# Will this change to a Trainium2 kernel pass its check?

The kernel runs 3 model parts in a row (switch, bloom560, glmedge) on the 8 cores of one Trainium2 chip. It is written with Tile and Bass and kept as a source tree under src/, which a build step joins into one file. The check builds it, runs it in the instruction-level simulator with the race detector on, and compares the outputs with a reference. The source before the change passes.

## The change

~~~diff
--- a/src/bloom560/outproj.py
+++ b/src/bloom560/outproj.py
@@ -17,8 +17,7 @@
     for lo, hi in HALVES:
         for r in range(8):
             last = nc.tensor.matmul(a.ps[:, lo:hi], a.got2[:, r, :], a.wo2[:, r, lo:hi], start=False, stop=r == 7, skip_group_check=True)
-            if r == 7 or not ticks:
-                ticks.append(k.pe(last))
+        ticks.append(k.pe(last))
     return ticks
 def norm(k, ticks):
     nc, a, pe, v, s, dve, act = k.nc, k.a, k.pe, k.nc.vector, k.nc.scalar, k.dve, k.act
--- a/src/bloom560/sections.py
+++ b/src/bloom560/sections.py
@@ -2,7 +2,8 @@
 from src.common.kernel import ACTF
 from src.common.norm import LN_EXP
 from src.common.order import finished, section
-from src.common.warm import after, touch, warm
+from src.common.stream import rest
+from src.common.warm import touch, warm
 from src.glmedge import front as glm_front
 from src.glmedge import load as glm_load
 from src.glmedge import mlp as glm_mlp
@@ -25,18 +26,18 @@
         pe="ps ident vrows wraw2 ba2 wext2 bx2 wqkv2 zall2_0 zall2_1 vt2 qa2 qb2 k2 p2 pt2 v2 nat2 zeros",
         act="ps zeros bias2 qa2 vt2 v2 s2 negm2 p2 pt2",
         dve="ps cols bias2 qb2 k2 alibi2 negm2 s2 pt2 rec2 nat2 mix2",
-        pool="strip3 zall2_1 seen",
+        pool="strip3",
     ):
         glm_front.constants(k)
         touch(k, pe="wqkv2", act="qa2 vt2 v2 p2", dve="k2 qb2 s2 mix2")
         biases = prepare.biases(k)
         warm(k, 3, 9)
-        after(k, k.nc.sync, "zall2_1")
-        load.load_up(k, (3, 4, 5, 6))
+        rest(k, "z2t")
+        load.load_up(k, (6,))
         k.dve.wait(k.nc.sync, biases)
         load.load_up(k, (2, 7))
         load.load_row_biases(k)
-        load.load_down(k, range(3))
+        load.load_down(k, range(5))
         attention.attention(k, biases)
 def feed(k):
     nc = k.nc
@@ -48,13 +49,12 @@
     ):
         gain = glm_load.load_gain(k)
         touch(k, pe="wo2 wu2_0 wu2_3 wu2_6 wu2_2 wu2_7 wd2_0 wd2_1", act="hid2", dve="z3 h3t")
+        rest(k, "mix2")
+        late = load.load_down(k, range(5, 8))
+        loaded = glm_load.load_gate_up(k) | {"g": gain}
         outproj.begin(k)
         warm(k, 2, 7)
-        arrived, *ticks = outproj.project(k)
-        k.pe.wait(nc.sync, arrived)
-        late = load.load_down(k, range(3, 8))
-        k.pe.wait(nc.sync, ticks[1])
-        loaded = glm_load.load_gate_up(k) | {"g": gain}
+        ticks = outproj.project(k)
         ready = outproj.norm(k, ticks)
         glm_front.own_rows(k)
         finished(k, k.dve, "own3")
--- a/src/common/constants.py
+++ b/src/common/constants.py
@@ -14,7 +14,6 @@
     ("ones", [128], BF),
     ("zeros", [512], BF),
     ("same16", [16], BF),
-    ("seen", [2], BF),
     ("side", [4], F32),
     ("sides", [2], F32),
 )
--- a/src/common/exchange.py
+++ b/src/common/exchange.py
@@ -26,22 +26,21 @@
             cc.wait_entry_barrier(synchronizes=[])
             masks = [get_cc_xor_peer_info(arm.logical ^ r, r, node_id_4=arm.node_id_4).peer_dma_mask for r in range(1, 8)]
             cc.wait_inc(cc.sems[0], sum(mask.bit_count() for mask in masks), acquire=[every])
-def rows_to_rank0(k, tile, every, out):
-    sync, n = k.nc.sync, tile.shape[1]
-    through_hbm = every is None
-    every = k.nc.dram_tensor(f"{tile.display_name}_all", [8, 128, n], BF) if through_hbm else every
-    rows = out[:, :].rearrange("(b r j) f -> b j r f", b=4, r=8)
-    own = lambda: sync.dma_start(out=rows[:, :, 0, :], in_=tile[:])
-    if through_hbm:
-        own()
-    def store(blocks):
-        if 0 in blocks and not through_hbm:
-            own()
+class Rows:
+    def __init__(self, k, tile, every, out):
+        self.k, self.tile, self.through_hbm = k, tile, every is None
+        self.every = k.nc.dram_tensor(f"{tile.name}_all", [8, 128, tile.shape[1]], BF) if self.through_hbm else every
+        self.rows = out[:, :].rearrange("(b r j) f -> b j r f", b=4, r=8)
+    def own(self):
+        self.k.nc.sync.dma_start(out=self.rows[:, :, 0, :], in_=self.tile[:])
+    def send(self):
+        every, hbm = self.every, self.through_hbm
+        to_rank0(self.k, self.tile[:], every[:, :, :], (lambda rank: every[rank, :, :]) if hbm else (lambda rank: every[:, rank, :]))
+    def store(self, blocks):
         for b in blocks:
-            part = every[1:, 32 * b : 32 * b + 32, :].rearrange("r j f -> j r f") if through_hbm else every[32 * b : 32 * b + 32, 1:, :]
-            sync.dma_start(out=rows[b, :, 1:, :], in_=part)
-    to_rank0(k, tile[:], every[:, :, :], (lambda rank: every[rank, :, :]) if through_hbm else (lambda rank: every[:, rank, :]))
-    return store
+            rows = slice(32 * b, 32 * b + 32)
+            part = self.every[1:, rows, :].rearrange("r j f -> j r f") if self.through_hbm else self.every[rows, 1:, :]
+            self.k.nc.sync.dma_start(out=self.rows[b, :, 1:, :], in_=part)
 def blocks_to_rank0(k, tile, every, out):
     k.nc.sync.dma_start(out=out[0:16, :], in_=tile[0:16, :])
     to_rank0(k, tile[0:16, :], every[:, :], lambda rank: every[16 * rank : 16 * rank + 16, :])
--- a/src/common/stream.py
+++ b/src/common/stream.py
@@ -19,4 +19,6 @@
 def landed(engine, *tickets):
     for sem, count in tickets:
         engine.wait_ge(sem, count)
+def rest(k, name):
+    k.stream.load(getattr(k.a, name), k.a.first_column(name)[0:1, :], k.ins["bloom560_b_o"][0:1].unsqueeze(0))
 
--- a/src/common/warm.py
+++ b/src/common/warm.py
@@ -12,7 +12,4 @@
             last = eng.activation(column(name), k.a.zeros[:, 0:1], ACTF.Copy) if eng is nc.scalar else eng.memset(column(name), 0.0)
         if names:
             c.wait(eng, c(last))
-def after(k, engine, name):
-    g = k.nc.gpsimd
-    k.pool.wait(engine, k.pool(g.tensor_copy(k.a.seen[0:1, 0:1], k.a.first_column(name)[0:1, :])))
 
--- a/src/glmedge/sections.py
+++ b/src/glmedge/sections.py
@@ -9,7 +9,7 @@
         dve="ps gate3 hid3 part3",
     ):
         k.nc.scalar.preload_act_table_set("silu_and_others")
-        touch(k, pe="w3g wd3 own3 y1b", act="x4 gate3 part3")
+        touch(k, pe="w3g own3 y1b", act="x4 gate3 part3")
         mlp.residual(k)
         warm(k, 3, 11)
         turned = mlp.turn(k)
--- a/src/schedule.py
+++ b/src/schedule.py
@@ -1,11 +1,12 @@
 from src.bloom560 import sections as bloom
-from src.common.exchange import blocks_to_rank0, exchange, on_rank0, rows_to_rank0
+from src.common.exchange import Rows, blocks_to_rank0, exchange, on_rank0
 from src.glmedge import sections as glm
 from src.switch import sections as switch
 from src.switch.fallback import fallback, read_flag
 HEADS, ROWS = "R p S t -> S p R t", "R (S j) a f -> S (R j) a f"
 def run(k):
     a = k.a
+    y0, y1 = Rows(k, a.y0b, None, k.outs[0]), Rows(k, a.y1b, a.y1all, k.outs[1])
     with k.tc.manual_schedule():
         switch.attend(k)
         exchange(k, [(a.got1[:], a.mix1[:])], rearrange=HEADS)
@@ -19,15 +20,16 @@
         halves = enumerate((a.zall2_0, a.zall2_1))
         exchange(k, [(out[:].rearrange("p r k t -> p r (k t)"), a.z2t[:, c, :, :].rearrange("p k t -> p (k t)")) for c, out in halves], repeat="R p f -> S p R f")
         bloom.attend(k)
+        y0.own()
         exchange(k, [(a.got2[:], a.mix2[:])], rearrange=HEADS)
-        store_y0 = rows_to_rank0(k, a.y0b, None, k.outs[0])
+        y0.send()
         bloom.feed(k)
         exchange(k, [(a.x4n[:], a.z4[1:32:2, :])], repeat="R j f -> S (R j) f")
-        store_y1 = rows_to_rank0(k, a.y1b, a.y1all, k.outs[1])
+        y1.send()
         glm.feed(k)
-        on_rank0(k, lambda: (store_y0(range(4)), store_y1(range(2))))
+        on_rank0(k, lambda: (y0.store(range(4)), y1.own(), y1.store(range(2))))
         exchange(k, [(a.parts3[:], a.part3[:])], rearrange="R (S j) f -> S (R j) f", sizes=dict(j=16))
         glm.finish(k)
-        on_rank0(k, lambda: store_y1(range(2, 4)))
+        on_rank0(k, lambda: y1.store(range(2, 4)))
         blocks_to_rank0(k, a.y2b, a.y2all, k.outs[2])
 
--- a/src/switch/sections.py
+++ b/src/switch/sections.py
@@ -3,7 +3,7 @@
 from src.common import columns, constants
 from src.common.norm import LN_EXP
 from src.common.order import finished, section
-from src.common.stream import landed
+from src.common.stream import landed, rest
 from src.common.warm import touch, warm
 from src.switch import attention, experts, front, load, outproj, qkv, route
 def attend(k):
@@ -99,6 +99,8 @@
         constants.build_rows(k)
         k.dve(k.nc.vector.tensor_copy(a.gm1f[:], a.gm1[:]))
         outproj.begin(k)
+        rest(k, "mix1")
+        bloom_load.load_up(k, (0, 1))
         touch(k, pe="wo1", act="sent", dve="h1", bank=6)
         ticks = outproj.project(k)
         outproj.select(k, ticks)
@@ -117,13 +119,12 @@
         touch(k, pe="compact", act="hc relu1", dve="hid1")
         warm(k, 5, 2)
         tail = k.pool(nc.gpsimd.memset(a.hid1[:, :, experts.SLOTS :], 0.0))
-        arrived = k.pe.n + 1
+        rest(k, "sent")
+        got_down = load.load_expert(k, "down")
+        bloom_load.load_out_projection(k)
+        bloom_load.load_up(k, (3, 4, 5))
         ready = experts.compaction(k)
         warm(k, 5, 3)
-        k.pe.wait(nc.sync, arrived)
-        got_down = load.load_expert(k, "down")
-        bloom_load.load_out_projection(k)
-        bloom_load.load_up(k, (0, 1))
         aside = prepare.alongside(k)
         hid = experts.gate_up(k, ready, aside)
         for _ in aside:
~~~

## Review

The diff adds rest(k, name), which loads one value of bloom560_b_o into first_column of z2t, mix2, mix1 and sent. It also drops wd3 from a touch. Where are first_column and the tiles z2t, mix1, mix2, sent, seen, wd3 and wd2 named or placed in src/?

~~~text
$ grep -rnE 'first_column|z2t|mix1|mix2|"sent|\.sent|seen|wd3|wd2|wu2' src
src/bloom560/sections.py:14:        act="ps zeros y0b mv2 z2t",
src/bloom560/sections.py:17:        touch(k, pe="comb", act="z2t", dve="y0b z2")
src/bloom560/sections.py:20:        finished(k, k.dve, "z2t", "ps")
src/bloom560/sections.py:27:        dve="ps cols bias2 qb2 k2 alibi2 negm2 s2 pt2 rec2 nat2 mix2",
src/bloom560/sections.py:28:        pool="strip3 zall2_1 seen",
src/bloom560/sections.py:31:        touch(k, pe="wqkv2", act="qa2 vt2 v2 p2", dve="k2 qb2 s2 mix2")
src/bloom560/sections.py:45:        pe="ps zeros ones brow2 ident y0b got2 wo2 z3 h3t hid2 y1b " + " ".join(f"wd2_{i}" for i in range(8)),
src/bloom560/sections.py:50:        touch(k, pe="wo2 wu2_0 wu2_3 wu2_6 wu2_2 wu2_7 wd2_0 wd2_1", act="hid2", dve="z3 h3t")
src/bloom560/sections.py:62:        finished(k, k.pe, *(f"wu2_{i}" for i in range(8)))
src/bloom560/mlp.py:16:                w = getattr(a, f"wu2_{t}")
src/bloom560/mlp.py:32:            w = getattr(a, f"wd2_{m // 4}")
src/bloom560/front.py:23:        out = a.z2t[:, :, 3 * i : 3 * i + 3, :].rearrange("p c k j -> p k c j")
src/bloom560/plan.py:3:    **{f"wd2_{c}": (WD2 + 8192 * c, [4, 1024], BF) for c in range(8)},
src/bloom560/plan.py:4:    **{f"wu2_{c}": (WU2 + 8192 * c, [4096], BF) for c in range(8)},
src/bloom560/plan.py:12:        ("y0b", [768], BF), ("z2", [768], BF), ("z2t", [2, 6, 64], BF), ("qa2", [1024], BF), ("qb2", [1024], BF), ("k2", [1024], BF),
src/bloom560/plan.py:15:    **stack(A0 + 22_016, ("zall2_0", [8, 6, 64], BF), ("zall2_1", [8, 6, 64], BF), ("mix2", [8, 128], BF), ("got2", [8, 128], BF)),
src/bloom560/attention.py:33:        out = self.k.a.mix2[64 * (g % 2) : 64 * (g % 2) + 64, :, 64 * (g // 2) : 64 * (g // 2) + 64]
src/bloom560/load.py:28:        tile = getattr(k.a, f"wu2_{c}")
src/bloom560/load.py:32:    tiles = {c: getattr(k.a, f"wd2_{c}") for c in chunks}
src/switch/experts.py:10:            last = chain(nc, outs[t], ((a.sent_in[:, h, t::KT], a.compact[:, h, 0:SLOTS]) for h in range(2)))
src/switch/sections.py:15:        dve="ps ga1 ga1f x1all junk_v r1 h1t side sides k1 qa1 qb1 bias_a bias_b s1 negm1 pt1 rec1 nat1 mix1",
src/switch/sections.py:16:        pool=constants.ALL + " gx2 bx2 wext2 v1 mix1",
src/switch/sections.py:21:        zeros = k.pool(nc.gpsimd.memset(a.mix1[:], 0.0))
src/switch/sections.py:102:        touch(k, pe="wo1", act="sent", dve="h1", bank=6)
src/switch/sections.py:105:        finished(k, k.act, "sent")
src/switch/sections.py:106:        finished(k, k.dve, "sent")
src/switch/plan.py:14:    **stack(A0 + 24_576, ("qa1", [1024], BF), ("k1", [1024], BF), ("v1", [8, 2, 65], BF), ("qb1", [512], BF), ("mix1", [8, 128], BF), ("got1", [8, 128], BF)),
src/switch/plan.py:18:        ("sent_in", [2, 768], BF), ("back_in", [2, 768], BF),
src/switch/plan.py:23:        ("h1", [768], BF), ("sent", [2, 768], BF), ("hc", [6, SLOTS], BF), ("hid1", [12, 192], BF), ("eo", [2, 768], BF),
src/switch/outproj.py:52:        c(s.activation(a.sent[:, h, :], rows, ACTF.Copy, scale=scale) if eng is s else v.tensor_scalar_mul(a.sent[:, h, :], rows, scale))
src/switch/attention.py:47:        mix = self.k.a.mix1
src/schedule.py:11:        exchange(k, [(a.got1[:], a.mix1[:])], rearrange=HEADS)
src/schedule.py:13:        exchange(k, [(a.sent_in[:], a.sent[:])], rearrange=ROWS, sizes=dict(j=16))
src/schedule.py:20:        exchange(k, [(out[:].rearrange("p r k t -> p r (k t)"), a.z2t[:, c, :, :].rearrange("p k t -> p (k t)")) for c, out in halves], repeat="R p f -> S p R f")
src/schedule.py:22:        exchange(k, [(a.got2[:], a.mix2[:])], rearrange=HEADS)
src/common/warm.py:7:    nc, column = k.nc, k.a.first_column
src/common/warm.py:17:    k.pool.wait(engine, k.pool(g.tensor_copy(k.a.seen[0:1, 0:1], k.a.first_column(name)[0:1, :])))
src/common/arena.py:26:    def first_column(self, name):
src/common/order.py:5:        self.seen = {}
src/common/order.py:11:        if tick > self.seen.get(engine, 0):
(54 lines in all)
~~~

The first grep showed plan entries with names and shapes in src/bloom560/plan.py lines 3 to 15 and src/switch/plan.py lines 14 to 23, with the offset bases not yet shown. What are the plan lines of src/bloom560/plan.py, so that the byte ranges of wu2, wd2 and wo2 can be compared?

~~~text
$ grep -rnE 'stack\(|\[.*\], (BF|F32|I32|U)|^[A-Z0-9_, ]+ = |^from|^def |^import' src/bloom560/plan.py
1:from src.common.arena import A0, BF, F32, W0, WD2, WO2, WQ2, WU2, stack
2:PLAN = {
3:    **{f"wd2_{c}": (WD2 + 8192 * c, [4, 1024], BF) for c in range(8)},
4:    **{f"wu2_{c}": (WU2 + 8192 * c, [4096], BF) for c in range(8)},
5:    **stack(WO2, ("wo2", [8, 1024], BF)),
6:    **stack(WQ2, ("wraw2", [3, 6, 128], BF), ("wqkv2", [6, 3, 128], BF), end=A0),
7:    **stack(WU2 + 16_384, ("wext2", [3, 6, 128], BF), end=WU2 + 21_504),
8:    **stack(W0 + 40_960, ("s2", [2, 1024], F32), ("p2", [2, 1024], BF), ("pt2", [2, 1024], BF), end=W0 + 57_344),
9:    **stack(W0 + 57_344, ("alibi2", [2, 1024], F32), end=WU2),
10:    **stack(
12:        ("y0b", [768], BF), ("z2", [768], BF), ("z2t", [2, 6, 64], BF), ("qa2", [1024], BF), ("qb2", [1024], BF), ("k2", [1024], BF),
13:        ("vt2", [1024], BF), ("v2", [8, 2, 65], BF), ("nat2", [4, 64], BF), end=A0 + 22_016,
15:    **stack(A0 + 22_016, ("zall2_0", [8, 6, 64], BF), ("zall2_1", [8, 6, 64], BF), ("mix2", [8, 128], BF), ("got2", [8, 128], BF)),
16:    **stack(A0 + 22_016, ("hid2", [32, 128], BF), ("h3t", [8, 128], BF), ("z3", [1024], BF)),
17:    **stack(A0 + 38_944, ("y1b", [1024], BF), ("brow2", [2, 1024], BF), end=A0 + 45_088),
18:    **stack(
20:        ("slope2", [2], BF), ("ga2", [6], BF), ("ba2", [6], BF), ("gx2", [6], BF), ("bx2", [6], BF), ("ga2f", [6], F32), ("gx2f", [6], F32),
21:        ("gm2", [8], BF), ("bm2", [8], BF), ("gm2f", [8], F32), ("bm2f", [8], F32), ("negm2", [16], F32), ("rec2", [8], F32), ("bias2", [4], F32), ("st2", [4, 6], F32), ("mv2", [2], F32), ("shift2", [1], F32), end=A0 + 48_160,
~~~

The grep gave nearly all of src/bloom560/plan.py: wd2_c lies at WD2 + 8192c, wu2_c at WU2 + 8192c, zall2_0, zall2_1, mix2 and got2 are stacked from A0 + 22_016, and z2t is in a stack whose limit is A0 + 22_016; the values of the bases were not shown. What do WD2, WU2, WO2, W0 and A0 equal in src/common/arena.py, the module line 1 imports, and what does first_column return?

~~~text
$ cat -n src/common/arena.py | sed -n '1,60p'
1	from concourse import mybir
2	BF, F32, I32 = mybir.dt.bfloat16, mybir.dt.float32, mybir.dt.int32
3	SIZE = {BF: 2, F32: 4, I32: 4}
4	BYTES = 210_944
5	W0 = 0
6	WD2, WU2, WO2, WQ2 = 0, 65_536, 131_072, 147_456
7	A0 = 158_208
8	C0 = 206_848
9	def nbytes(free, dtype):
10	    n = SIZE[dtype]
11	    for x in free:
12	        n *= x
13	    return n
14	class Arena:
15	    def __init__(self, tc, *plans):
16	        nc = tc.nc
17	        nc.alloc_sbuf_tensor("arena", [128, BYTES], mybir.dt.uint8)
18	        base = nc.sbuf_base - BYTES
19	        self.plan = {}
20	        for plan in plans:
21	            for name, (offset, free, dtype) in plan.items():
22	                assert name not in self.plan and offset % 32 == 0 and offset + nbytes(free, dtype) <= BYTES, name
23	                self.plan[name] = (offset, free, dtype)
24	                setattr(self, name, nc.alloc_sbuf_tensor_at(name, [128, *free], dtype, offset=base + offset))
25	        self.ps = nc.alloc_psum_tensor("ps", [128, 4096], F32)
26	    def first_column(self, name):
27	        column = getattr(self, name)[:]
28	        while len(column.shape) > 2:
29	            column = column[:, 0]
30	        return column[:, 0:1]
31	    def bank(self, b, n=1, dtype=F32):
32	        view = self.ps[:, 512 * b : 512 * (b + n)]
33	        return view if dtype == F32 else view.bitcast(dtype)
34	def stack(base, *items, end=BYTES):
35	    plan, at = {}, base
36	    for name, free, dtype in items:
37	        plan[name] = (at, free, dtype)
38	        at += -(-nbytes(free, dtype) // 32) * 32
39	    assert at <= end, (items[-1][0], at, end)
40	    return plan
~~~

Lines 5 to 7 answer the base question: WD2 is 0, WU2 65_536, WO2 131_072, A0 158_208; first_column takes the first element per partition. So wd2_5 shares bytes 40_960 to 49_151 with s2, wd2_7 with alibi2. Which tiles of src/switch/plan.py, found by the first grep, share bytes with wu2_0 to wu2_6?

~~~text
$ cat -n src/switch/plan.py | sed -n '1,40p'
1	from src.common.arena import A0, BF, F32, I32, WD2, WU2, stack
2	from src.switch.config import SLOTS
3	E0 = WD2
4	N0 = WU2 + 37_376
5	PLAN = {
6	    **stack(E0, ("w_e_gate", [6, 1536], BF), ("w_e_up", [6, 1536], BF), ("w_e_down", [12, 768], BF), end=WU2),
7	    **stack(N0, ("w_raw", [3, 6, 192], BF)),
8	    **stack(N0 + 11_520, ("wo1", [8, 768], BF), end=WU2 + 65_536),
9	    **stack(WU2 + 28_672, ("xo", [768], BF)),
10	    **stack(WU2 + 30_720, ("bias_a", [1920], BF), ("bias_b", [1408], BF), end=N0),
11	    **stack(A0, ("x1all", [8, 768], BF), ("h1t", [6, 1024], BF)),
12	    **stack(A0, ("s1", [2, 1024], F32), ("p1", [2, 1024], BF), ("nat1", [4, 64], BF)),
13	    **stack(WU2 + 24_576, ("pt1", [2, 1024], BF)),
14	    **stack(A0 + 24_576, ("qa1", [1024], BF), ("k1", [1024], BF), ("v1", [8, 2, 65], BF), ("qb1", [512], BF), ("mix1", [8, 128], BF), ("got1", [8, 128], BF)),
15	    **stack(
16	        A0 + 35_872,
17	        ("sel", [2, 128], BF), ("comb", [2, 128], BF), ("compact", [2, 256], BF), ("expand", [2, 2, 128], BF),
18	        ("sent_in", [2, 768], BF), ("back_in", [2, 768], BF),
19	    ),
20	    **stack(WU2 + 21_504, ("junk_v", [768], BF), ("junk_s", [768], BF)),
21	    **stack(
22	        A0,
23	        ("h1", [768], BF), ("sent", [2, 768], BF), ("hc", [6, SLOTS], BF), ("hid1", [12, 192], BF), ("eo", [2, 768], BF),
24	        ("back", [2, 768], BF), ("relu1", [2, SLOTS], F32), end=A0 + 22_016,
25	    ),
26	    **stack(
27	        A0 + 48_160,
28	        ("r1", [8], F32), ("negm1", [12], F32), ("rec1", [4], F32), ("rr", [8], F32), ("rhl", [2], BF), end=A0 + 48_640,
29	    ),
30	}
31	FALLBACK = stack(
32	    A0 + 18_912,
33	    ("fh", [768], BF), ("ft", [6, 128], BF), ("facc", [768], F32), ("fw", [2, 6, 128], BF), ("fd", [768], BF), ("frelu", [128], F32),
34	    ("fhid", [128], BF), ("fgate", [1], F32), ("fterm", [2, 768], BF), end=A0 + 35_872,
35	)
36	ROUTE = stack(
37	    WU2 + 61_184,
38	    ("count", [256], F32),
39	    ("pos16", [2, 16], F32),
40	    ("row16", [2], F32),
~~~

Lines 6 to 20 show w_e_down at 36_864 to 55_295, over wd2_4 to wd2_6, and wo1 from WU2 + 48_896, so its first 256 bytes lie in wu2_5; nothing there starts at WU2 + 0. Which stacks in src/glmedge are placed on WU2, WD2, W0, WO2 or A0?

~~~text
$ grep -rnE '(stack\(|W0|WD2|WU2|WO2|WQ2|A0 \+|C0|E0|N0).*|\("(zall3|w3[a-z]*|wd3|gate3|part3|parts3|y1all|x4n?|z4|y2b|y2all)",|"wd3|wd3' src/glmedge
src/glmedge/sections.py:7:        pe="ps w3g w3u x4n x4 own3 y1b hid3 wd3 zeros ident",
src/glmedge/sections.py:12:        touch(k, pe="w3g wd3 own3 y1b", act="x4 gate3 part3")
src/glmedge/mlp.py:59:            last = nc.tensor.matmul(a.bank(BANKS[n]), a.hid3[:, m, :], a.wd3[:, m, 512 * n : 512 * n + 512], start=False, stop=m == FT - 1)
src/glmedge/plan.py:1:from src.common.arena import A0, BF, F32, WO2, WU2, stack
src/glmedge/plan.py:3:    **stack(WO2, ("w3g", [2, 8, 768], BF), ("w3u", [2, 8, 768], BF), end=A0 + 22_016),
src/glmedge/plan.py:4:    **stack(WU2, ("wd3", [6, 2048], BF)),
src/glmedge/plan.py:5:    **stack(A0 + 22_016, ("part3", [2048], BF), ("parts3", [2048], BF)),
src/glmedge/plan.py:6:    **stack(A0 + 22_016, ("z4", [1024], BF)),
src/glmedge/plan.py:7:    **stack(WU2 + 24_576, ("y2all", [2048], BF), ("y1all", [8, 1024], BF), ("y2b", [2048], BF)),
src/glmedge/plan.py:8:    **stack(A0 + 30_208, ("hid3", [6, 128], BF), ("gate3", [768], F32), ("x4", [8, 128], BF), ("junk3", [512], BF), end=A0 + 38_400),
src/glmedge/plan.py:9:    **stack(A0 + 45_088, ("x4n", [1024], BF)),
src/glmedge/plan.py:10:    **stack(
src/glmedge/plan.py:11:        A0 + 38_400,
src/glmedge/plan.py:13:        end=A0 + 38_944,
src/glmedge/plan.py:15:    **stack(A0 + 48_160, ("strip3", [240], BF)),
src/glmedge/load.py:13:        k.stream.load(k.a.wd3, k.a.wd3[:, i : i + 2, :], w[:, i : i + 2, :])
~~~

src/glmedge/plan.py line 3 puts w3g and w3u from WO2, over wo2 at 131_072, and line 4 puts wd3 on WU2, over wu2_0 to wu2_2; the changed feed calls load_gate_up before outproj.project. Hazards so far: w3g over unread wo2, w3u over y0b, wd2_5 over s2, wu2_3 and wu2_5 over switch tiles. What does src/glmedge/load.py write, and behind which waits?

~~~text
$ cat -n src/glmedge/load.py | sed -n '1,40p'
1	def load_gain(k):
2	    st, a, g = k.stream, k.a, k.ins["glmedge_g_m"]
3	    return [st.load(a.g3, a.g3[:, h, :], g[1024 * h : 1024 * h + 1024].rearrange("(p k) -> p k", p=128)) for h in range(2)]
4	def load_gate_up(k):
5	    st, a, got = k.stream, k.a, {}
6	    for name, tile in (("gate", a.w3g), ("up", a.w3u)):
7	        w = k.ins[f"glmedge_w_{name}"][:, :].rearrange("(h p k) f -> h p k f", h=2, p=128)
8	        got[name] = [st.load(tile, tile[:, h, :, :], w[h, :, :, :]) for h in range(2)]
9	    return got
10	def load_down(k):
11	    w = k.ins["glmedge_w_down"][:, :].rearrange("(k p) f -> p k f", p=128)
12	    for i in range(0, 6, 2):
13	        k.stream.load(k.a.wd3, k.a.wd3[:, i : i + 2, :], w[:, i : i + 2, :])
~~~

Lines 4 to 9 of src/glmedge/load.py write all four halves of w3g and w3u through stream.load, with no wait of their own. What does the Stream class of src/common/stream.py, which the diff patches, do before a load: does it wait on semaphores?

~~~text
$ grep -rnE '.*' src/common/stream.py
1:RING = 16
2:class Stream:
3:    def __init__(self, tc):
4:        self.queue = tc.nc.sync
5:        self.ring = [tc.alloc_semaphore(f"load{i}") for i in range(RING)]
6:        self.next, self.counts, self.done = 0, [0] * RING, {}
7:    def reset(self):
8:        self.counts, self.done = [0] * RING, {}
9:    def load(self, tensor, out, in_):
10:        i = self.next
11:        self.next = (i + 1) % RING
12:        sem = self.ring[i]
13:        if self.counts[i]:
14:            self.queue.wait_ge(sem, self.counts[i])
15:        self.queue.dma_start(out=out, in_=in_).then_inc(sem, 16)
16:        self.counts[i] += 16
17:        self.done.setdefault((sem, self.counts[i]), []).append(tensor[:])
18:        return sem, self.counts[i]
19:def landed(engine, *tickets):
20:    for sem, count in tickets:
21:        engine.wait_ge(sem, count)
~~~

Lines 9 to 18 show that the one wait load itself issues is on its own ring semaphore, so reuse of the bytes has to be ordered elsewhere. What do section, finished and the engine counters of src/common/order.py, which the first grep pointed to at lines 5 and 11, declare or wait for, and does a section order overlapping tiles?

~~~text
$ cat -n src/common/order.py | sed -n '1,75p'
1	from contextlib import contextmanager
2	class Counter:
3	    def __init__(self, tc, name, engine):
4	        self.sem, self.engine, self.n = tc.alloc_semaphore(name), engine, 0
5	        self.seen = {}
6	    def __call__(self, ins, by=1):
7	        ins.then_inc(self.sem, by)
8	        self.n += by
9	        return self.n
10	    def wait(self, engine, tick):
11	        if tick > self.seen.get(engine, 0):
12	            engine.wait_ge(self.sem, tick)
13	            self.seen[engine] = tick
14	    def reset(self):
15	        self.n, self.seen = 0, {}
16	def finished(k, counter, *names):
17	    k.early.setdefault((counter.sem, counter.n), []).extend(getattr(k.a, x)[:] for x in names)
18	@contextmanager
19	def section(k, name, **uses):
20	    counters = dict(pe=k.pe, act=k.act, dve=k.dve, pool=k.pool)
21	    for c in counters.values():
22	        c.reset()
23	    k.stream.reset()
24	    k.early, done = {}, {}
25	    with k.tc.tile_critical(name=name, done=done):
26	        yield
27	        for which, names in uses.items():
28	            c = counters[which]
29	            assert c.n, (name, which)
30	            done.setdefault((c.sem, c.n), []).extend(getattr(k.a, x)[:] for x in names.split())
31	        for key, tensors in (*k.early.items(), *k.stream.done.items()):
32	            done.setdefault(key, []).extend(tensors)
~~~

Lines 20 to 32 show that a section is one tile_critical block whose tickets are published through done; those lines do not show whether overlapping tiles are ordered inside. The w3g hazard lies in the feed that the diff reorders. Where do src/bloom560/sections.py lines 22 to 66 touch wo2, call project, and wait on the sync queue?

~~~text
$ cat -n src/bloom560/sections.py | sed -n '10,66p'
10	def begin(k):
11	    with section(
12	        k, "bloom_norm",
13	        pe="ps comb back_in ident z2 zeros",
14	        act="ps zeros y0b mv2 z2t",
15	        dve="y0b st2 mv2 z2 qa2 qb2 v2",
16	    ):
17	        touch(k, pe="comb", act="z2t", dve="y0b z2")
18	        k.act.wait(k.nc.scalar, k.act(k.nc.scalar.activation(k.a.y0b[:, 767:768], k.a.zeros[:, 0:1], ACTF.Copy)))
19	        front.norm(k, *combine.combine(k))
20	        finished(k, k.dve, "z2t", "ps")
21	        prepare.pad(k)
22	def attend(k):
23	    with section(
24	        k, "bloom_attention",
25	        pe="ps ident vrows wraw2 ba2 wext2 bx2 wqkv2 zall2_0 zall2_1 vt2 qa2 qb2 k2 p2 pt2 v2 nat2 zeros",
26	        act="ps zeros bias2 qa2 vt2 v2 s2 negm2 p2 pt2",
27	        dve="ps cols bias2 qb2 k2 alibi2 negm2 s2 pt2 rec2 nat2 mix2",
28	        pool="strip3 zall2_1 seen",
29	    ):
30	        glm_front.constants(k)
31	        touch(k, pe="wqkv2", act="qa2 vt2 v2 p2", dve="k2 qb2 s2 mix2")
32	        biases = prepare.biases(k)
33	        warm(k, 3, 9)
34	        after(k, k.nc.sync, "zall2_1")
35	        load.load_up(k, (3, 4, 5, 6))
36	        k.dve.wait(k.nc.sync, biases)
37	        load.load_up(k, (2, 7))
38	        load.load_row_biases(k)
39	        load.load_down(k, range(3))
40	        attention.attention(k, biases)
41	def feed(k):
42	    nc = k.nc
43	    with section(
44	        k, "bloom_mlp",
45	        pe="ps zeros ones brow2 ident y0b got2 wo2 z3 h3t hid2 y1b " + " ".join(f"wd2_{i}" for i in range(8)),
46	        act="ps zeros mv2 shift2 z3 h3t gm2f bm2f hid2 cols r3",
47	        dve="g3 g3f w3u",
48	    ):
49	        gain = glm_load.load_gain(k)
50	        touch(k, pe="wo2 wu2_0 wu2_3 wu2_6 wu2_2 wu2_7 wd2_0 wd2_1", act="hid2", dve="z3 h3t")
51	        outproj.begin(k)
52	        warm(k, 2, 7)
53	        arrived, *ticks = outproj.project(k)
54	        k.pe.wait(nc.sync, arrived)
55	        late = load.load_down(k, range(3, 8))
56	        k.pe.wait(nc.sync, ticks[1])
57	        loaded = glm_load.load_gate_up(k) | {"g": gain}
58	        ready = outproj.norm(k, ticks)
59	        glm_front.own_rows(k)
60	        finished(k, k.dve, "own3")
61	        gelu = mlp.up(k, ready)
62	        finished(k, k.pe, *(f"wu2_{i}" for i in range(8)))
63	        k.pe.wait(nc.sync, k.pe.n)
64	        glm_load.load_down(k)
65	        nc.scalar.preload_act_table_set(LN_EXP)
66	        glm_mlp.fold(k, loaded, "gate", range(8))
~~~

Lines 51 to 57 show the old guard: sync waits for ticks[1] of outproj.project before load_gate_up, and the diff deletes it while wo2 is still to be read. Inside the bloom_mlp section nothing else seen orders it. What do the Tile pages in docs/ say tile_critical tracks between instructions within one block?

~~~text
$ grep -rnE 'tile_critical|[Rr]ace detect|now another|stale read|inside a critical|critical (section|block)' docs
(library or docs, not printed)
~~~

The grep pointed to docs/trainium-docs/programming-models/02-tile.md: line 118 says the body is raw Bass and gains no waits between its own instructions, which leaves w3g over wo2 without a Tile guard. With done=, as section uses, how do lines 118 to 165 describe entry waits and overlapping accesses?

~~~text
$ cat -n docs/trainium-docs/programming-models/02-tile.md | sed -n '116,168p'
(library or docs, not printed)
~~~

Lines 151 to 154 answer it: with done=, Tile holds an instruction of the body until what came earlier on its tensors is complete, and it orders tensors that alloc_sbuf_tensor_at placed on shared bytes under different names in ordinary code and across a section's edges. The order of w3g against wo2 inside bloom_mlp is left to the kernel. Does src/bloom560/outproj.py, whose project the diff patches, read wo2 and y0b on engines after begin, and with which waits?

~~~text
$ cat -n src/bloom560/outproj.py | sed -n '1,45p'
1	from src.bloom560.config import EPS, KT
2	from src.common.arena import BF
3	from src.common.kernel import ACTF, ALU
4	from src.common.warm import warm
5	HALVES = ((0, 512), (512, 1024))
6	def row_bias(k, i, lo, start=False):
7	    return k.nc.tensor.matmul(k.a.ps[:, lo : lo + 512], k.a.ones[0:1, :], k.a.brow2[0:1, i, lo : lo + 512], start=start, stop=False, skip_group_check=True)
8	def begin(k):
9	    nc, a = k.nc, k.a
10	    for lo, _ in HALVES:
11	        row_bias(k, 0, lo, start=True)
12	    for lo, hi, at in ((0, 512, 0), (512, 768, 512), (768, 1024, 0)):
13	        nc.tensor.matmul(a.ps[:, lo:hi], a.ident[:], a.y0b[:, at : at + hi - lo], start=False, stop=False, skip_group_check=True)
14	def project(k):
15	    nc, a = k.nc, k.a
16	    ticks = []
17	    for lo, hi in HALVES:
18	        for r in range(8):
19	            last = nc.tensor.matmul(a.ps[:, lo:hi], a.got2[:, r, :], a.wo2[:, r, lo:hi], start=False, stop=r == 7, skip_group_check=True)
20	            if r == 7 or not ticks:
21	                ticks.append(k.pe(last))
22	    return ticks
23	def norm(k, ticks):
24	    nc, a, pe, v, s, dve, act = k.nc, k.a, k.pe, k.nc.vector, k.nc.scalar, k.dve, k.act
25	    warm(k, 3, 12)
26	    for i, (lo, hi) in enumerate(HALVES):
27	        pe.wait(v, ticks[i])
28	        last = v.bn_stats(out=a.st2[:, i, :], in_=a.ps[:, lo:hi])
29	    dve.wait(v, dve(last))
30	    dve.wait(s, dve(v.bn_aggr(out=a.mv2[:], in_=a.st2[:, 0:2, :])))
31	    act.wait(s, act(s.activation(a.mv2[:, 1:2], a.mv2[:, 1:2], ACTF.Ln, bias=EPS)))
32	    rstd = act(s.activation(a.mv2[:, 1:2], a.mv2[:, 1:2], ACTF.Exp, scale=-0.5))
33	    act.wait(v, rstd)
34	    shift = dve(v.scalar_tensor_tensor(a.shift2[:], a.mv2[:, 0:1], -1.0, a.mv2[:, 1:2], op0=ALU.mult, op1=ALU.mult))
35	    first = dve(v.tensor_scalar(a.z3[:, 0:512], a.ps[:, 0:512], a.mv2[:, 0:1], a.mv2[:, 1:2], op0=ALU.subtract, op1=ALU.mult))
36	    dve.wait(s, shift)
37	    second = act(s.activation(a.z3[:, 512:1024], a.ps[:, 512:1024], ACTF.Identity, bias=a.shift2[:], scale=a.mv2[:, 1:2]))
38	    dve.wait(nc.tensor, first)
39	    act.wait(nc.tensor, second)
40	    ready = {}
41	    for odd, bank, eng in ((0, 2, v), (1, 7, s)):
42	        zt = a.bank(bank, dtype=BF)
43	        for t in range(odd, KT, 2):
44	            last = nc.tensor.transpose(zt[:, 64 * (t - odd) : 64 * (t - odd) + 128], a.z3[:, t::KT], a.ident[:])
45	        pe.wait(eng, pe(last))
~~~

The last result shows project reading wo2 on nc.tensor at line 19 with no wait there on any stream ticket. Old ticks[1] covered the second half's last matmul, and sync waited for it. The patch removes this wait and traces load_gate_up before outproj.project. Wd2_3 ends at 32_768 and wd2_4 at 40_960, where s2 starts; other hazards stay partly unread. Does the check report an unordered pair on wo2 bytes?

## Verdict

1. The change moves load_down(5..7) and load_gate_up in bloom_mlp ahead of outproj.begin and project, removes the sync waits for arrived and ticks[1], and puts rest(k, "mix2") first.
2. w3g starts at WO2 (src/glmedge/plan.py line 3), where wo2 occupies 131_072 to 147_455. Each w3g half takes 8 * 768 * 2 = 12_288 bytes, so both halves overwrite wo2.
3. Before: sync waited for ticks[1], the r == 7 matmul of the second half (src/bloom560/outproj.py lines 17 to 21), the last read of wo2 in project.
4. Now: rest writes one element of mix2, so that load waits for earlier work on mix2, likely the exchange. The one wait that stream.load itself issues is on its own ring semaphore. With done=, Tile holds an instruction of the body until what came earlier on its tensors is complete and orders aliases placed by alloc_sbuf_tensor_at under different names across a section's edges, but it adds no waits between the instructions of a body (02-tile.md lines 118, 151 to 154), and section opens tile_critical with done. Neither begin nor project waits for the loads.
5. Main risk: the w3g DMA and the PE reads of wo2 are unordered in one body, so the race detector likely reports them; values could also be wrong.
6. wd2_3 ends at 32_768 and wd2_4 at 40_960, where s2 begins, so loading them during attention does not touch s2.
7. Still open: w3u over y0b, whose exact offset was not read, is likely a second such pair; the loads of wd2_5 to wd2_7 over s2, p2, pt2 and alibi2, traced behind the rest load of mix2; the loads of wu2_3 to wu2_5 over switch tiles, traced behind that of sent; queue order in exchange was not read.

Forecast: data race.

## The check

~~~text
tile_stack_switch_bloom560_glmedge.py: 40 modules, 1618 lines
E   concourse.bass_interp.WorkerRaceCondition: Worker process crashed during simulation: 1 (exit code 1), 4 (exit code 1), 5 (exit code 1), 6 (exit code 1), 8 (exit code 1)
E   Worker 1 raised bass_rust.RaceCondition: Single-core race (core 0)
E   WRITE(timed_kernel/w3g_236) without proper synchronization with prior op READ(timed_kernel/wo2_193) which is PE instruction #930, but this WRITE is only synchronized with PE instructions through #929. The current op is SDMA packets on HWDGE queue of SP (qSPDynamicHW) engines 0,1,2,3,4,5,6,7,8,9,10,11,12,13,14,15 (#79 on engine 0).
E   Prior Instruction I-2662 :  PE Matmult wait:S[load8]>=64 out=[dt.float32@ps_set+3584:[[4096, 1], [1, 1]]] in=[dt.bfloat16@timed_kernel/zeros_105_set:[[512, 128], [1, 1]], dt.bfloat16@timed_kernel/wo2_193_set:[[8192, 128], [1, 1]]] start_tensor_calc=True stop_tensor_calc=True tile_size=(128, 32) tile_position=(0, 0)  layer=timed_kernel
E   Current Instruction I-2679 :  SP DMACopy wait:S[load14]>=64 out=[dt.bfloat16@timed_kernel/w3g_236_set:[[12288, 128], [1, 6144]]] in=[dt.bfloat16@glmedge_w_gate_set:[[6144, 128], [1, 6144]]] queue=qSPDynamicHW mode=Copy oob_is_err=True cce_op=AluOpType.bypass single_packet=False ant_dge_precooked=True  update:S[load14]+=16 layer=timed_kernel
E   Prior READ AP: PhysicalAccessPattern(ap=[[8192, 128], [1, 1]], offset=0, dtype=dt.bfloat16, dynamic_ap_info=None, memref='timed_kernel/wo2_193', memsetref='timed_kernel/wo2_193_set', shape_register=None, bass_ap=None)
E   Current WRITE AP: PhysicalAccessPattern(ap=[[12288, 128], [1, 6144]], offset=0, dtype=dt.bfloat16, dynamic_ap_info=None, memref='timed_kernel/w3g_236', memsetref='timed_kernel/w3g_236_set', shape_register=None, bass_ap=None)
E   Shadow view of prior READ:1247
E   Shadow view of current WRITE:1266
E   Prior Instruction Traceback:
E     File "test_sim_stack_switch_bloom560_glmedge.py", line 1161, in test_tile_stack_switch_bloom560_glmedge
E       _rtest()
E     File "test_sim_stack_switch_bloom560_glmedge.py", line 867, in test_tile_stack_switch_bloom560_glmedge
E       _ret = tile_stack_switch_bloom560_glmedge_kernel(tc, ins, outs)
E     File "src/main.py:29, in tile_stack_switch_bloom560_glmedge_kernel
E       schedule__run(k)
E     File "src/schedule.py:26, in schedule__run
E       bloom560_sections__feed(k)
E     File "src/bloom560/sections.py:51, in bloom560_sections__feed
E       common_warm__touch(k, pe="wo2 wu2_0 wu2_3 wu2_6 wu2_2 wu2_7 wd2_0 wd2_1", act="hid2", dve="z3 h3t")
E     File "src/common/warm.py:9, in common_warm__touch
E       nc.tensor.matmul(k.a.bank(bank)[0:1, 0:1], column(name), k.a.zeros[:, 0:1], start=True, stop=True)
E   Current Instruction Traceback:
E     File "test_sim_stack_switch_bloom560_glmedge.py", line 1161, in test_tile_stack_switch_bloom560_glmedge
E       _rtest()
E     File "test_sim_stack_switch_bloom560_glmedge.py", line 867, in test_tile_stack_switch_bloom560_glmedge
E       _ret = tile_stack_switch_bloom560_glmedge_kernel(tc, ins, outs)
E     File "src/main.py:29, in tile_stack_switch_bloom560_glmedge_kernel
E       schedule__run(k)
E     File "src/schedule.py:26, in schedule__run
E       bloom560_sections__feed(k)
E     File "src/bloom560/sections.py:54, in bloom560_sections__feed
E       loaded = glmedge_load__load_gate_up(k) | {"g": gain}
E     File "src/glmedge/load.py:8, in glmedge_load__load_gate_up
E       got[name] = [st.load(tile, tile[:, h, :, :], w[h, :, :, :]) for h in range(2)]
E     File "src/common/stream.py:15, in load
E       self.queue.dma_start(out=out, in_=in_).then_inc(sem, 16)
E   caused by RuntimeError: in instruction I-2679: OpDebugInfo(OpDebugInfoData { op_name: None, tensorizer_id: None, filename: Some("tile_stack_switch_bloom560_glmedge.py"), lineno: Some(92), bass_funcname: Some("common_stream__Stream.load"), kernel_name: Some("test_tile_stack_switch_bloom560_glmedge:timed_kernel"), 
E   (The other workers' errors are in this exception's `raised`, and on stderr.)
1 failed
~~~

## Finding the cause

The check reported a single-core race between the w3g write of load_gate_up and a PE read of wo2, here the touch at src/common/warm.py line 9, ahead of project. Which lines of the changed feed in src/bloom560/sections.py stand between touch, the loads and outproj.project, and what uses loaded and late later?

~~~text
$ cat -n src/bloom560/sections.py | sed -n '22,80p'
22	        prepare.pad(k)
23	def attend(k):
24	    with section(
25	        k, "bloom_attention",
26	        pe="ps ident vrows wraw2 ba2 wext2 bx2 wqkv2 zall2_0 zall2_1 vt2 qa2 qb2 k2 p2 pt2 v2 nat2 zeros",
27	        act="ps zeros bias2 qa2 vt2 v2 s2 negm2 p2 pt2",
28	        dve="ps cols bias2 qb2 k2 alibi2 negm2 s2 pt2 rec2 nat2 mix2",
29	        pool="strip3",
30	    ):
31	        glm_front.constants(k)
32	        touch(k, pe="wqkv2", act="qa2 vt2 v2 p2", dve="k2 qb2 s2 mix2")
33	        biases = prepare.biases(k)
34	        warm(k, 3, 9)
35	        rest(k, "z2t")
36	        load.load_up(k, (6,))
37	        k.dve.wait(k.nc.sync, biases)
38	        load.load_up(k, (2, 7))
39	        load.load_row_biases(k)
40	        load.load_down(k, range(5))
41	        attention.attention(k, biases)
42	def feed(k):
43	    nc = k.nc
44	    with section(
45	        k, "bloom_mlp",
46	        pe="ps zeros ones brow2 ident y0b got2 wo2 z3 h3t hid2 y1b " + " ".join(f"wd2_{i}" for i in range(8)),
47	        act="ps zeros mv2 shift2 z3 h3t gm2f bm2f hid2 cols r3",
48	        dve="g3 g3f w3u",
49	    ):
50	        gain = glm_load.load_gain(k)
51	        touch(k, pe="wo2 wu2_0 wu2_3 wu2_6 wu2_2 wu2_7 wd2_0 wd2_1", act="hid2", dve="z3 h3t")
52	        rest(k, "mix2")
53	        late = load.load_down(k, range(5, 8))
54	        loaded = glm_load.load_gate_up(k) | {"g": gain}
55	        outproj.begin(k)
56	        warm(k, 2, 7)
57	        ticks = outproj.project(k)
58	        ready = outproj.norm(k, ticks)
59	        glm_front.own_rows(k)
60	        finished(k, k.dve, "own3")
61	        gelu = mlp.up(k, ready)
62	        finished(k, k.pe, *(f"wu2_{i}" for i in range(8)))
63	        k.pe.wait(nc.sync, k.pe.n)
64	        glm_load.load_down(k)
65	        nc.scalar.preload_act_table_set(LN_EXP)
66	        glm_mlp.fold(k, loaded, "gate", range(8))
67	        done = mlp.down(k, gelu, late)
68	        warm(k, 3, 10)
69	        glm_front.scale(k, *glm_front.round_rows(k, done))
70	        finished(k, k.dve, *"ps st2 mv2 shift2 z3 h3t gm2f bm2f junk3 r3 strip3 w3g z4".split())
71	        glm_mlp.fold(k, loaded, "up", range(8))
~~~

Lines 51 to 57 show touch, then the loads, then project, with no wait of sync on a PE tick between; late now holds chunks 5 to 7, and wd2_3 and wd2_4 come from bloom_attention. How does down in src/bloom560/mlp.py, called at line 67, wait on late for each wd2 chunk, and does any chunk lack a ticket?

~~~text
$ cat -n src/bloom560/mlp.py | sed -n '1,50p'
1	from src.bloom560.config import FT, KT
2	from src.bloom560.outproj import HALVES, row_bias
3	from src.common.columns import turned
4	from src.common.kernel import ACTF
5	def up(k, ready):
6	    nc, a, pe, act, s = k.nc, k.a, k.pe, k.act, k.nc.scalar
7	    ticks = []
8	    for g in range(FT // 4):
9	        bank = a.bank(3 + g % 4)
10	        if g >= 4:
11	            act.wait(nc.tensor, ticks[g - 4])
12	        for m in range(4 * g, 4 * g + 4):
13	            for t in range(KT):
14	                if g == 0:
15	                    ready[t][0].wait(nc.tensor, ready[t][1])
16	                w = getattr(a, f"wu2_{t}")
17	                last = nc.tensor.matmul(bank[:, 128 * (m % 4) : 128 * (m % 4) + 128], w[:, 128 * m : 128 * m + 128], a.h3t[:, t, :], start=t == 0, stop=t == KT - 1)
18	        pe.wait(s, pe(last))
19	        for m in range(4 * g, 4 * g + 4):
20	            last = s.activation(a.hid2[:, m, :], bank[:, 128 * (m % 4) : 128 * (m % 4) + 128], ACTF.Gelu_apprx_tanh, bias=turned(a, "bloom560_b_up", m))
21	        ticks.append(act(last))
22	    return ticks
23	def down(k, ticks, late):
24	    nc, a = k.nc, k.a
25	    done = []
26	    for lo, hi in HALVES:
27	        row_bias(k, 1, lo)
28	        for m in range(FT):
29	            k.act.wait(nc.tensor, ticks[m // 4])
30	            if lo == 0 and m % 4 == 0 and m // 4 in late:
31	                nc.tensor.wait_ge(*late[m // 4])
32	            w = getattr(a, f"wd2_{m // 4}")
33	            last = nc.tensor.matmul(a.ps[:, lo:hi], a.hid2[:, m, :], w[:, m % 4, lo:hi], start=False, stop=m == FT - 1, skip_group_check=True)
34	        done.append(k.pe(last))
35	    return done
~~~

Lines 29 to 33 answer that chunks 5 to 7 have a wait on a late ticket; wd2_3 and wd2_4 have none there, but their load tickets are listed in the done of bloom_attention, and Tile holds later code that depends on the use of a listed tile until its value is reached (02-tile.md line 153). The race lies in load_gate_up alone as far as printed. Does the check pass when that call follows project behind a sync wait on ticks[1]?

The detector names the SP DMA that writes w3g (src/glmedge/load.py line 8, src/common/stream.py line 15) and a PE read of wo2 in touch (src/common/warm.py line 9). Both tensors start at WO2. The section bloom_mlp is a tile_critical body, where Tile adds no waits between instructions, and the one wait that Stream.load itself issues is on its own ring semaphore. The patch moved load_gate_up to src/bloom560/sections.py line 54, before outproj.project at line 57, and deleted k.pe.wait(nc.sync, ticks[1]). The DMA is ordered with PE only through instruction 929; the touch read is 930, and the 16 matmuls of project that read wo2 come later still. rest on mix2 orders sync against work on mix2, not against these reads.

~~~diff
--- a/src/bloom560/sections.py
+++ b/src/bloom560/sections.py
@@ -51,10 +51,11 @@
         touch(k, pe="wo2 wu2_0 wu2_3 wu2_6 wu2_2 wu2_7 wd2_0 wd2_1", act="hid2", dve="z3 h3t")
         rest(k, "mix2")
         late = load.load_down(k, range(5, 8))
-        loaded = glm_load.load_gate_up(k) | {"g": gain}
         outproj.begin(k)
         warm(k, 2, 7)
         ticks = outproj.project(k)
+        k.pe.wait(nc.sync, ticks[1])
+        loaded = glm_load.load_gate_up(k) | {"g": gain}
         ready = outproj.norm(k, ticks)
         glm_front.own_rows(k)
         finished(k, k.dve, "own3")
~~~

The race between w3g and wo2 should go away, because sync waits for the last matmul of project, which also follows the touch and begin on PE. The early loads of wd2_5 to wd2_7 stay. The check likely passes; a further race elsewhere in the change remains possible.

~~~text
tile_stack_switch_bloom560_glmedge.py: 40 modules, 1619 lines
Relative error of output 0 in the simulator: 4.361e-03
Relative error of output 1 in the simulator: 7.084e-03
Relative error of output 2 in the simulator: 8.276e-03
1 passed
~~~

The fix was run again with one part left out at a time (lines of the changed kernel):
- src/bloom560/sections.py:54: needed; without it: E   concourse.bass_interp.WorkerRaceCondition: Worker process crashed during simulation: 1 (exit code 1), 2 (exit code 1), 5 (exit code 1)
- src/bloom560/sections.py:58: needed; without it: E   NameError: name 'loaded' is not defined

## Why

In src/bloom560/sections.py the change issues load_gate_up on the sync queue before outproj.project and deletes k.pe.wait(nc.sync, ticks[1]). w3g and wo2 both start at WO2, and bloom_mlp is a tile_critical body, between whose instructions Tile adds no waits (02-tile.md line 118). The run raised RaceCondition for the w3g write against the wo2 read by touch at src/common/warm.py line 9, PE instruction 930; the write was synchronized with PE only through 929. The matmuls of project read wo2 later still. With load_gate_up moved behind project and the wait restored, the check passed; with the early load at line 54 left in, it raised WorkerRaceCondition. No run separates the wait from the move. In these runs, loading w3g before project without the PE wait failed, while loading it after project behind a sync wait on ticks[1] held.

Read before the verdict: src/common/arena.py:1-60, src/switch/plan.py:1-40, src/glmedge/load.py:1-40, src/common/order.py:1-75, src/bloom560/sections.py:10-66, docs/trainium-docs/programming-models/02-tile.md:116-168, src/bloom560/outproj.py:1-45.
